# Will this change to a Trainium2 kernel pass its check?

The kernel runs 3 model parts in a row (granite350, mixerl, yuan) on the 8 cores of one Trainium2 chip. It is written with Tile and Bass and kept as a source tree under src/, which a build step joins into one file. The check builds it, runs it in the instruction-level simulator with the race detector on, and compares the outputs with a reference. The source before the change passes.

## The change

~~~diff
--- a/src/granite350/attention.py
+++ b/src/granite350/attention.py
@@ -11,22 +11,20 @@
     warm.keep(S, nc, k, 6, 12)
     ready, vx = keys.run(S, nc, k)
     k.attn = State(ready, vx)
-    for kv in range(2):
-        first(S, nc, k, kv)
+    for t in range(4):
+        scores.unit(S, nc, k, 0, t)
+    scores.rows(S, nc, k, 0)
     for kv in range(4):
-        scores.rows(S, nc, k, kv)
-        probs.head(S, nc, k, kv)
-        if kv < 2:
-            first(S, nc, k, kv + 2)
-        if kv == 2:
-            flip(S, nc, k, 0)
+        between = [lambda: None] * len(probs.PACKS)
+        if kv < 3:
+            between = [lambda t=t: scores.unit(S, nc, k, kv + 1, t) for t in range(4)] + [lambda: scores.rows(S, nc, k, kv + 1)]
+        elif kv == 3:
+            between[0] = lambda: flip(S, nc, k, 0)
+        probs.head(S, nc, k, kv, between)
     flip(S, nc, k, 1)
     S.leave(S.pe, m.kall, m.kT, m.qT, m.mrow, m.vx, m.mixN, c.ident, c.mask, c.maskT, c.zeros, *m.p)
     S.leave(S.act, m.kT, m.qT, *m.p)
     S.leave(S.dve, m.kT, m.mrow, m.mixN, m.mixT, m.small)
-def first(S, nc, k, kv):
-    for t in range(4):
-        scores.unit(S, nc, k, kv, t)
 def flip(S, nc, k, kp):
     m, c, st = k.g, k.consts, k.attn
     S.pe.wait(S.dve, st.max_done[15])
--- a/src/granite350/front.py
+++ b/src/granite350/front.py
@@ -5,9 +5,9 @@
 from src.granite350 import config as C
 from src.granite350 import plan, rope
 def load(S, nc, k):
-    for name, tile in (("x", k.g.x), ("cos", k.cos), ("sin", k.sin)):
-        rows = k.w[name].rearrange("(j c i) d -> j c i d", c=8, i=C.OWN)[:, bass.ds(k.pid_sp, 1), :, :]
-        nc.sync.dma_start(out=tile[:], in_=rows).then_inc(k.sems[name], 16)
+    for name, tile, eng, pid in (("x", k.g.x, nc.sync, k.pid_sp), ("cos", k.cos, nc.scalar, k.pid_act), ("sin", k.sin, nc.scalar, k.pid_act)):
+        rows = k.w[name].rearrange("(j c i) d -> j c i d", c=8, i=C.OWN)[:, bass.ds(pid, 1), :, :]
+        eng.dma_start(out=tile[:], in_=rows).then_inc(k.sems[name], 16)
         k.loaded[name] = (k.sems[name], S.loading(k.sems[name], tile))
 def run(S, nc, k):
     m, c, ar = k.g, k.consts, k.arena
--- a/src/granite350/plan.py
+++ b/src/granite350/plan.py
@@ -39,9 +39,9 @@
 def loads(stream, w):
     def rows(name, h, cols=slice(0, 1024)):
         return w[name].rearrange("(h p k) n -> p h k n", h=2, k=4)[:, h, :, cols]
-    def half(h, q):
-        return lambda t: t[:, q, 4 * h : 4 * h + 4, :]
-    kv = [(rows(n, h, slice(0, 256)), half(h, q)) for q, n in enumerate(("w_k", "w_v")) for h in range(2)]
+    kv = []
+    for q, n in enumerate(("w_k", "w_v")):
+        kv.append((w[n].rearrange("(h p k) n -> p h (k n)", h=2, k=4), lambda t, q=q: t[:, q].rearrange("p (h k) n -> p h (k n)", h=2)))
     stream.add("wkv", [128, 2, 8, 256], kv)
     for h in range(2):
         stream.add(f"w_q{h}", [128, 4, 1024], [(rows("w_q", h), lambda t: t[:])])
--- a/src/granite350/probs.py
+++ b/src/granite350/probs.py
@@ -6,13 +6,14 @@
     for b in pack:
         yield b, at, 4 - b // 2
         at += 128 * (4 - b // 2)
-def head(S, nc, k, kv):
+def head(S, nc, k, kv, between):
     st = k.attn
     S.pe.wait(S.act, st.rows_done[kv])
     for i, pack in enumerate(PACKS):
         _scores(S, nc, k, kv, pack)
         if i:
             _values(S, nc, k, kv, i - 1)
+        between[i]()
     _values(S, nc, k, kv, len(PACKS) - 1)
     _normalize(S, nc, k, kv)
 def _scores(S, nc, k, kv, pack):
--- a/src/granite350/query.py
+++ b/src/granite350/query.py
@@ -11,7 +11,7 @@
                 if h == 1 and i == 3:
                     k.q_done[n] = S.pe.mark(last)
     rotated = []
-    for n, (line, eng) in enumerate(((S.pool, nc.gpsimd), (S.dve, nc.vector))):
+    for n, (line, eng) in enumerate(((S.dve, nc.vector), (S.pool, nc.gpsimd))):
         half = slice(512 * n, 512 * n + 512)
         a, b = m.rope_a[:, half], m.rope_b[:, half]
         S.dve.wait(S.pe, k.q_done[n])
@@ -28,9 +28,8 @@
         line.wait(S.pe, t)
         src = bank[0:64, 0:512].rearrange("p (g j i) -> p g j i", g=4, i=16)
         emptied[kv % 2] = line.mark(copy(m.qT[0:64, kv].rearrange("p j g i -> p g j i"), src))
-    c.turn_rows(S, nc, ar.bank(4))
-    S.leave(S.pe, m.hT, m.qr, c.ident, c.raw, ar.pairs[0], ar.pairs[2], ar.pairs[3], *[k.stream.tiles[f"w_q{n}"] for n in range(2)])
-    S.leave(S.dve, m.rope_a, m.rope_b, m.qr, m.qT, m.small, c.gains, c.cols, k.cos, k.sin, ar.pairs[0], ar.pairs[2], ar.pairs[3])
+    S.leave(S.pe, m.hT, m.qr, c.ident, ar.pairs[0], ar.pairs[3], *[k.stream.tiles[f"w_q{n}"] for n in range(2)])
+    S.leave(S.dve, m.rope_a, m.rope_b, m.qr, m.qT, m.small, k.cos, k.sin, ar.pairs[0], ar.pairs[3])
     S.leave(S.act, m.qT, ar.pairs[3])
     S.leave(S.pool, m.qr, m.rope_a, m.rope_b)
 
--- a/src/mixerl/channels.py
+++ b/src/mixerl/channels.py
@@ -2,24 +2,24 @@
 from src.common.matmul import accumulate
 from src.common.types import ACT, BF
 from src.mixerl import config as C
-def norm(S, nc, k, group):
+NORM_BANKS = (4, 5, 6)
+def norm(S, nc, k, j):
     m, c, ar = k.m, k.consts, k.arena
-    k.hT_ready = []
-    for j in group:
-        h = norms.layernorm(S, nc, m.hj[j][:].rearrange("p (c f) -> p c f", c=8), m.x2full[:, :, j, :], m.small[:, 16 * j : 16 * j + 16], C.EPS, c.half[:])
-        S.pe.wait(S.dve, h)
-        out = ar.bank(j).bitcast(BF)
-        t = transpose.blocks(S, nc, c.ident, [out[:, 128 * i : 128 * i + 128] for i in range(8)], [m.hj[j][:].rearrange("p (q i) -> p i q", i=8)[:, i, :] for i in range(8)])
-        marks = []
-        for line, copy, a in ((S.act, nc.scalar.copy, 0), (S.dve, nc.vector.tensor_copy, 64)):
-            line.wait(S.pe, t)
-            marks.append((line, line.mark(copy(m.hT[a : a + 64, :, 128 * j : 128 * j + 128], out[a : a + 64, :].rearrange("p (i t) -> p i t", i=8)))))
-        k.hT_ready += marks
+    h = norms.layernorm(S, nc, m.hj[j][:].rearrange("p (c f) -> p c f", c=8), m.x2full[:, :, j, :], m.small[:, 16 * j : 16 * j + 16], C.EPS, c.half[:])
+    S.pe.wait(S.dve, h)
+    out = ar.bank(NORM_BANKS[j]).bitcast(BF)
+    t = transpose.blocks(S, nc, c.ident, [out[:, 128 * i : 128 * i + 128] for i in range(8)], [m.hj[j][:].rearrange("p (q i) -> p i q", i=8)[:, i, :] for i in range(8)])
+    k.hT_ready[j] = []
+    for line, copy, a in ((S.act, nc.scalar.copy, 0), (S.dve, nc.vector.tensor_copy, 64)):
+        line.wait(S.pe, t)
+        dst = m.hT[a : a + 64, :, 128 * j : 128 * j + 128]
+        k.hT_ready[j].append((line, line.mark(copy(dst, out[a : a + 64, :].rearrange("p (i t) -> p i t", i=8)))))
 def up(S, nc, k, group):
     m, ar = k.m, k.arena
     w = k.stream.need(S, S.pe, "m_up")
-    for mark in k.hT_ready:
-        S.pe.wait(*mark)
+    for j in group:
+        for mark in k.hT_ready[j]:
+            S.pe.wait(*mark)
     cols = slice(128 * group[0], 128 * group[-1] + 128)
     k.gelu_done = []
     for n in range(4):
@@ -32,6 +32,9 @@
     w = k.stream.need(S, S.pe, "m_down")
     for mark in k.gelu_done:
         S.pe.wait(S.act, mark)
+    for j in range(3):
+        for mark in k.hT_ready.get(j, ()):
+            S.pe.wait(*mark)
     for i, j in enumerate(group):
         for n in range(2):
             out = ar.bank(4 + 2 * i + n)
@@ -39,14 +42,26 @@
             line, copy = ((S.act, nc.scalar.copy), (S.dve, nc.vector.tensor_copy))[n]
             line.wait(S.pe, t)
             line.mark(copy(part[:, 4 * n : 4 * n + 4, i, :], out.rearrange("p (c f) -> p c f", c=4)))
-def run(S, nc, k, group, part):
-    m, c = k.m, k.consts
-    pairs = k.arena.pairs[0 : 2 + len(group)]
-    norm(S, nc, k, group)
+def first(S, nc, k):
+    m, c, ar = k.m, k.consts, k.arena
+    group = C.GROUPS[0]
+    k.hT_ready = {}
+    for j in group:
+        norm(S, nc, k, j)
     up(S, nc, k, group)
-    down(S, nc, k, group, part)
-    S.leave(S.pe, m.hT, m.gc, c.ident, k.stream.tiles["m_up"], k.stream.tiles["m_down"], *pairs, *[m.hj[j] for j in group])
-    S.leave(S.act, m.hT, m.gc, m.b_up, part, *pairs)
-    S.leave(S.dve, m.x2full, m.hT, m.small, part, *pairs, *[m.hj[j] for j in group])
+    norm(S, nc, k, 2)
+    down(S, nc, k, group, m.part[0])
+    S.leave(S.pe, m.hT, m.gc, c.ident, k.stream.tiles["m_up"], k.stream.tiles["m_down"], *ar.pairs, *m.hj)
+    S.leave(S.act, m.hT, m.gc, m.b_up, m.part[0], *ar.pairs)
+    S.leave(S.dve, m.x2full, m.hT, m.small, m.part[0], *ar.pairs, *m.hj)
     S.leave(S.pool, m.small, c.half)
+def second(S, nc, k):
+    m, ar = k.m, k.arena
+    group = C.GROUPS[1]
+    k.hT_ready = {j: [] for j in group}
+    up(S, nc, k, group)
+    down(S, nc, k, group, m.part[1])
+    S.leave(S.pe, m.hT, m.gc, k.stream.tiles["m_up"], k.stream.tiles["m_down"], *ar.pairs[0:3])
+    S.leave(S.act, m.gc, m.b_up, m.part[1], *ar.pairs[0:3])
+    S.leave(S.dve, m.part[1], ar.pairs[2])
 
--- a/src/schedule.py
+++ b/src/schedule.py
@@ -6,6 +6,7 @@
 from src.common.exchange import Exchange
 from src.common.section import Beats
 from src.common.stream import Stream
+from src.common import warm
 from src.common.types import BF
 from src.granite350 import attention, front, mixout, mlp, query
 from src.granite350 import config as granite_config
@@ -25,7 +26,7 @@
     k.w = {n.removeprefix("granite350_"): v for n, v in ins.items() if n.startswith("granite350_")}
     mw = {n.removeprefix("mixerl_"): v for n, v in ins.items() if n.startswith("mixerl_")}
     yw = {n.removeprefix("yuan_"): v for n, v in ins.items() if n.startswith("yuan_")}
-    k.pid_sp, k.pid_pool = nc.sync.partition_id(), nc.gpsimd.partition_id()
+    k.pid_sp, k.pid_act, k.pid_pool = (e.partition_id() for e in (nc.sync, nc.scalar, nc.gpsimd))
     k.g, k.m, k.y = granite_plan.tensors(ar), mixer_plan.tensors(ar), yuan_plan.tensors(ar)
     region = Region(ar, CONST, RECV)
     k.consts = c = Consts(region, granite_config.BIG)
@@ -55,13 +56,8 @@
         with k.beats.section("granite_front") as S:
             front.load(S, nc, k)
             k.loaded["gains"] = k.consts.load_gains(S, nc.scalar, k.sems["gains"], 0, 2)
-            k.stream.issue(S, "wkv")
-            k.consts.load_gains(S, nc.sync, k.sems["late"], 2, 4)
-            k.consts.load_rows(S, nc.sync, k.sems["rows"])
-            for tile, src in k.rows:
-                nc.sync.dma_start(out=tile[:], in_=src[:].unsqueeze(0).broadcast_to((128, 128))).then_inc(k.sems["own"], 16)
-                S.loading(k.sems["own"], tile)
             k.stream.issue(S, "w_q1")
+            late(S, nc, k)
             front.run(S, nc, k)
         sent = [ex.send(g.kall[:], g.kr[:], repeat="R (j i) f -> S (R i) j f", sizes={"i": 16})]
         sent.append(ex.send(g.vall[:], g.v[:], repeat="R (j i) f -> S (R i) j f", sizes={"i": 16}))
@@ -75,32 +71,31 @@
             mixout.run(S, nc, k)
             k.stream.issue(S, "m_tok", {"w_down3": k.wo_done})
             mlp.hidden(S, nc, k)
-            blocks = [k.gate_up_done[b, q] for b in range(2) for q in range(2) for _ in range(2)]
-            k.stream.issue(S, "y_in5", zip(("m_up", "m_down", "y_in0", "y_in1", "y_in2", "y_in3", "y_in4", "y_in5"), blocks))
             mlp.down(S, nc, k)
         early = slice(0, granite_config.EARLY)
         sent = [ex.send(m.xt[:], g.y0[early, :], rearrange="R (j i) (S f) -> S (R i) j f", sizes={"i": 16})]
         with k.beats.section("mixer_hand") as S:
-            k.stream.issue(S, "y_down1")
             hand.run(S, nc, k)
         sent.append(ex.send(m.ht[:], m.hn[early, :], rearrange="R (j i) (S f) -> S (R i) j f", sizes={"i": 16}))
+        with k.beats.section("mixer_columns") as S:
+            columns(S, nc, k)
+        ex.receive(*sent)
+        with k.beats.section("mixer_tokens") as S:
+            k.stream.pause(m.xt, m.ht)
+            k.stream.issue(S, "m_up")
+            tokens.run(S, nc, k)
+        sent = [ex.send(m.x2full[:].rearrange("p c j f -> p c (j f)"), m.x2b[:].rearrange("p j f -> p (j f)"), repeat="R p f -> S p R f")]
         with k.beats.section("mixer_fold") as S:
             fold.run(S, nc, k)
-            S.pool.mark(nc.gpsimd.tensor_copy(k.consts.ident32[:], k.consts.ident[:]))
-            S.leave(S.pool, k.consts.ident32, k.consts.ident)
         ex.receive(*sent)
-        with k.beats.section("mixer_tokens") as S:
-            tokens.run(S, nc, k)
-        sent = [ex.send(m.x2full[:].rearrange("p c j f -> p c (j f)"), m.x2b[:].rearrange("p j f -> p (j f)"), repeat="R p f -> S p R f")]
-        with k.beats.section("yuan_fold0") as S:
-            k.stream.issue(S, "y_down2")
-            yuan_fold.run(S, nc, k, range(0, 3))
-        ex.receive(*sent)
-        partial = []
-        for i, group in enumerate(mixer_config.GROUPS):
-            with k.beats.section(f"mixer_channels{i}") as S:
-                channels.run(S, nc, k, group, m.part[i])
-            partial.append(ex.send(flat(m.got[i]), flat(m.part[i], True), rearrange="R p (S f) -> S p R f"))
+        with k.beats.section("mixer_channels0") as S:
+            k.stream.pause(m.x2full)
+            k.stream.issue(S, "y_in3")
+            channels.first(S, nc, k)
+        partial = [ex.send(flat(m.got[0]), flat(m.part[0], True), rearrange="R p (S f) -> S p R f")]
+        with k.beats.section("mixer_channels1") as S:
+            channels.second(S, nc, k)
+        partial.append(ex.send(flat(m.got[1]), flat(m.part[1], True), rearrange="R p (S f) -> S p R f"))
         finished = []
         for i in range(2):
             ex.receive(partial[i])
@@ -108,8 +103,9 @@
                 output.run(S, nc, k, i)
             finished.append(ex.send(flat(m.y1[i]), m.y1o[i][:].rearrange("p j f -> p (j f)"), repeat="R p f -> S p R f"))
             if i == 0:
-                with k.beats.section("yuan_fold1") as S:
-                    yuan_fold.run(S, nc, k, range(3, 8))
+                with k.beats.section("yuan_fold0") as S:
+                    k.stream.issue(S, "y_down2")
+                    yuan_fold.run(S, nc, k, range(0, 8))
         ex.receive(finished[0])
         rest = [ex.send(y.y0[:], g.y0[:], repeat="R p f -> S p R f")]
         with k.beats.section("yuan_hidden") as S:
@@ -132,6 +128,21 @@
             last.append(ex.send(y.y2[t][:], y.out[t][:], repeat="R p f -> S p R f"))
         ex.receive(finished[1], *rest)
         store(nc, k, outs, last, ex)
+def columns(S, nc, k):
+    c = k.consts
+    c.turn_rows(S, nc, k.arena.bank(6))
+    S.pool.mark(nc.gpsimd.tensor_copy(c.ident32[:], c.ident[:]))
+    warm.keep(S, nc, k, 7, 28)
+    S.pe.mark(nc.tensor.matmul(k.arena.bank(7)[:, 0:128], lhsT=c.ident[:], rhs=c.ident[:], start=True, stop=True))
+    S.leave(S.pe, c.raw, c.ident, c.zeros, k.arena.pairs[3])
+    S.leave(S.dve, c.gains, c.cols, k.arena.pairs[3])
+    S.leave(S.pool, c.ident, c.ident32)
+def late(S, nc, k):
+    k.consts.load_gains(S, nc.sync, k.sems["late"], 2, 4)
+    k.consts.load_rows(S, nc.sync, k.sems["rows"])
+    for tile, src in k.rows:
+        nc.sync.dma_start(out=tile[:], in_=src[:].unsqueeze(0).broadcast_to((128, 128))).then_inc(k.sems["own"], 16)
+        S.loading(k.sems["own"], tile)
 def flat(tile, whole=False):
     return tile[:].rearrange("p c j f -> p (c j f)" if whole else "p c j f -> p c (j f)")
 def store(nc, k, outs, last, ex):
~~~

## Review

The change moves loads to another queue, reorders attention, splits the mixer channels and shifts stream issues. What order of sections, stream issues, exchanges and tile set-up do lines 1 to 80 of src/schedule.py give before the change?

~~~text
$ cat -n src/schedule.py | sed -n '1,80p'
1	from contextlib import ExitStack
2	from types import SimpleNamespace
3	import concourse.bass as bass
4	from src.common.arena import CONST, RECV, Arena, Region
5	from src.common.consts import Consts
6	from src.common.exchange import Exchange
7	from src.common.section import Beats
8	from src.common.stream import Stream
9	from src.common.types import BF
10	from src.granite350 import attention, front, mixout, mlp, query
11	from src.granite350 import config as granite_config
12	from src.granite350 import plan as granite_plan
13	from src.mixerl import channels, fold, hand, output, tokens
14	from src.mixerl import config as mixer_config
15	from src.mixerl import plan as mixer_plan
16	from src.yuan import fold as yuan_fold
17	from src.yuan import hidden
18	from src.yuan import norm as yuan_norm
19	from src.yuan import output as yuan_output
20	from src.yuan import plan as yuan_plan
21	def setup(tc, ins, stack):
22	    nc = tc.nc
23	    k = SimpleNamespace(loaded={}, gate_up_done={}, q_done={})
24	    k.arena = ar = Arena(nc, stack)
25	    k.w = {n.removeprefix("granite350_"): v for n, v in ins.items() if n.startswith("granite350_")}
26	    mw = {n.removeprefix("mixerl_"): v for n, v in ins.items() if n.startswith("mixerl_")}
27	    yw = {n.removeprefix("yuan_"): v for n, v in ins.items() if n.startswith("yuan_")}
28	    k.pid_sp, k.pid_pool = nc.sync.partition_id(), nc.gpsimd.partition_id()
29	    k.g, k.m, k.y = granite_plan.tensors(ar), mixer_plan.tensors(ar), yuan_plan.tensors(ar)
30	    region = Region(ar, CONST, RECV)
31	    k.consts = c = Consts(region, granite_config.BIG)
32	    k.cos, k.sin = region("cos", [128, 32], BF, 2), region("sin", [128, 32], BF, 2)
33	    k.g_t, k.b_t, k.b_dn = (region(n, [128, 128], BF, 2) for n in ("g_t", "b_t", "b_dn"))
34	    k.b_c16 = region("b_c16", [128, 8], BF, 2)
35	    k.rows = [(k.g_t, mw["g_t0"]), (k.b_t, mw["b_t0"]), (k.b_dn, mw["b_c0down"])]
36	    k.g_a, k.g_m = (c.gain(k.w[n], granite_plan.ORDER) for n in ("g_a", "g_m"))
37	    k.g_c, k.b_c = (c.gain(mw[n], "(p k) -> p k") for n in ("g_c0", "b_c0"))
38	    k.b_tu, k.b_td, k.b_up, k.g_y = (c.turned(v) for v in (mw["b_tu0"], mw["b_td0"], mw["b_c0up"], yw["g_m"]))
39	    k.ss1, k.r1, k.ss2, k.r2 = (k.g.small[:, i : i + 1] for i in range(4))
40	    k.stream = Stream(ar, tc)
41	    granite_plan.loads(k.stream, k.w)
42	    mixer_plan.loads(k.stream, mw)
43	    yuan_plan.loads(k.stream, yw)
44	    k.beats = Beats(tc)
45	    k.sems = {n: tc.alloc_semaphore(f"in_{n}") for n in ("x", "cos", "sin", "gains", "late", "rows", "own")}
46	    return k
47	def run(tc, ins, outs):
48	    nc = tc.nc
49	    with ExitStack() as stack:
50	        k = setup(tc, ins, stack)
51	        g, m, y = k.g, k.m, k.y
52	        buffers = [g.kall, g.vall, m.xt, m.ht, m.x2full, *m.got, *m.y1, *y.got, y.y0, *y.y2]
53	        stack.enter_context(tc.manual_schedule())
54	        ex = Exchange(tc, stack, buffers, 14)
55	        with k.beats.section("granite_front") as S:
56	            front.load(S, nc, k)
57	            k.loaded["gains"] = k.consts.load_gains(S, nc.scalar, k.sems["gains"], 0, 2)
58	            k.stream.issue(S, "wkv")
59	            k.consts.load_gains(S, nc.sync, k.sems["late"], 2, 4)
60	            k.consts.load_rows(S, nc.sync, k.sems["rows"])
61	            for tile, src in k.rows:
62	                nc.sync.dma_start(out=tile[:], in_=src[:].unsqueeze(0).broadcast_to((128, 128))).then_inc(k.sems["own"], 16)
63	                S.loading(k.sems["own"], tile)
64	            k.stream.issue(S, "w_q1")
65	            front.run(S, nc, k)
66	        sent = [ex.send(g.kall[:], g.kr[:], repeat="R (j i) f -> S (R i) j f", sizes={"i": 16})]
67	        sent.append(ex.send(g.vall[:], g.v[:], repeat="R (j i) f -> S (R i) j f", sizes={"i": 16}))
68	        with k.beats.section("granite_query") as S:
69	            query.run(S, nc, k)
70	        ex.receive(*sent)
71	        with k.beats.section("granite_body") as S:
72	            k.stream.pause(g.kall, g.vall)
73	            k.stream.issue(S, "w_down2")
74	            attention.run(S, nc, k)
75	            mixout.run(S, nc, k)
76	            k.stream.issue(S, "m_tok", {"w_down3": k.wo_done})
77	            mlp.hidden(S, nc, k)
78	            blocks = [k.gate_up_done[b, q] for b in range(2) for q in range(2) for _ in range(2)]
79	            k.stream.issue(S, "y_in5", zip(("m_up", "m_down", "y_in0", "y_in1", "y_in2", "y_in3", "y_in4", "y_in5"), blocks))
80	            mlp.down(S, nc, k)
~~~

The change adds calls of k.stream.pause and moves issues. What do issue, need, pause and add in src/common/stream.py do with queues, slots and semaphores?

~~~text
$ cat -n src/common/stream.py | sed -n '1,33p'
1	from src.common.arena import SLOT, SLOTS
2	from src.common.types import BF
3	RINGS = 16
4	class Stream:
5	    def __init__(self, arena, tc):
6	        self.nc, self.arena, self.n = tc.nc, arena, 0
7	        self.sems = [tc.alloc_semaphore(f"ring{i}") for i in range(RINGS)]
8	        self.plan, self.tiles, self.due = [], {}, {}
9	    def add(self, name, shape, parts):
10	        self.plan.append((name, shape, parts))
11	    def issue(self, S, upto, credits=()):
12	        credits = dict(credits)
13	        while True:
14	            name, shape, parts = self.plan[self.n]
15	            sem, slot = self.sems[self.n % RINGS], self.n % SLOTS
16	            tile = self.arena.place(name, shape, BF, SLOT * slot)
17	            if name in credits:
18	                self.nc.sync.wait_ge(S.pe.sem, credits[name])
19	            for src, part in parts:
20	                self.nc.sync.dma_start(out=part(tile), in_=src).then_inc(sem, 16)
21	            self.tiles[name] = tile
22	            self.due[name] = (S, sem, S.loading(sem, tile, 16 * len(parts)))
23	            self.n += 1
24	            if name == upto:
25	                return
26	    def pause(self, *buffers):
27	        self.nc.sync.keepalive_nop([self.nc.sync.lower_ap(b[:]) for b in buffers])
28	    def need(self, S, line, name):
29	        sect, sem, value = self.due[name]
30	        if sect is S and line.met.get(sem, 0) < value:
31	            line.eng.wait_ge(sem, value)
32	            line.met[sem] = value
33	        return self.tiles[name]
~~~

Streams place tiles at SLOT times n modulo SLOTS, issue on sync, use 16 ring semaphores, and need waits just inside the issuing section; pause hands its buffers to keepalive_nop on sync. src/common/section.py likely defines wait, mark, leave and loading. How does a section order its instructions with the sections before it?

~~~text
$ cat -n src/common/section.py | sed -n '1,43p'
1	class Line:
2	    def __init__(self, eng, sem):
3	        self.eng, self.sem, self.n, self.met = eng, sem, 0, {}
4	    def mark(self, inst):
5	        inst.then_inc(self.sem, 1)
6	        self.n += 1
7	        return self.n
8	    def settle(self, inst):
9	        self.wait(self, self.mark(inst))
10	        return self.n
11	    def wait(self, line, n):
12	        if n > self.met.get(line, 0):
13	            self.eng.wait_ge(line.sem, n)
14	            self.met[line] = n
15	class Section:
16	    def __init__(self, tc, sems, name):
17	        self.tc, self.name, self.done = tc, name, {}
18	        nc = tc.nc
19	        self.pe, self.act, self.dve, self.pool = (Line(e, s) for e, s in zip((nc.tensor, nc.scalar, nc.vector, nc.gpsimd), sems))
20	        self.loads = {}
21	    def __enter__(self):
22	        self.body = self.tc.tile_critical(name=self.name, done=self.done)
23	        self.body.__enter__()
24	        return self
25	    def __exit__(self, *exc):
26	        for line in (self.pe, self.act, self.dve, self.pool):
27	            if line.n:
28	                self.done.setdefault((line.sem, line.n), [])
29	        return self.body.__exit__(*exc)
30	    def leave(self, line, *tensors):
31	        if line.n:
32	            self.done.setdefault((line.sem, line.n), []).extend(t[:] for t in tensors)
33	    def loading(self, sem, tensor, count=16):
34	        self.loads[sem] = self.loads.get(sem, 0) + count
35	        self.done.setdefault((sem, self.loads[sem]), []).append(tensor[:])
36	        return self.loads[sem]
37	class Beats:
38	    def __init__(self, tc):
39	        self.tc, self.k = tc, 0
40	        self.sets = [[tc.alloc_semaphore(f"{e}{i}") for e in ("pe", "act", "dve", "pool")] for i in range(2)]
41	    def section(self, name):
42	        self.k += 1
43	        return Section(self.tc, self.sets[self.k % 2], name)
~~~

Section lines count marks from zero and hand done pairs to tile_critical. The change moves turn_rows and load_gains; what do those read, write and wait on in src/common/consts.py?

~~~text
$ cat -n src/common/consts.py | sed -n '1,60p'
1	import concourse.bass as bass
2	from src.common.types import ALU, BF, F32
3	class Consts:
4	    def __init__(self, region, big):
5	        self.big = big
6	        self.ident = region("ident", [128, 128], BF, 2)
7	        self.ident32 = region("ident32", [128, 128], F32, 4)
8	        self.tri = region("tri", [128, 128], BF, 2)
9	        self.maskT = region("maskT", [128, 2, 128], BF, 2)
10	        self.mask = region("mask", [128, 2, 128], BF, 2)
11	        self.half = region("half", [128, 1], F32, 4)
12	        self.zeros = region("zeros", [128, 256], BF, 2)
13	        self.raw = region("raw", [32, 128], BF, 2)
14	        self.gains = region("gains", [128, 32], BF, 2)
15	        self.cols = region("cols", [128, 64], F32, 4)
16	        self.gain_parts, self.row_parts = [], []
17	    def gain(self, src, order):
18	        i = len(self.gain_parts)
19	        self.gain_parts.append((self.gains[:, 8 * i : 8 * i + 8], src.rearrange(order, p=128, k=8 if "h" not in order else 4)))
20	        return self.cols[:, 8 * i : 8 * i + 8]
21	    def turned(self, src):
22	        at, n = sum(b - a for a, b, _ in self.row_parts), src.shape[0] // 128
23	        self.row_parts.append((at, at + n, src))
24	        return self.cols[:, 32 + at : 32 + at + n]
25	    def load_gains(self, S, eng, sem, a, b):
26	        for dst, src in self.gain_parts[a:b]:
27	            if len(src.shape) == 3:
28	                dst = dst.rearrange("p (h k) -> p h k", h=2)
29	            eng.dma_start(out=dst, in_=src).then_inc(sem, 16)
30	        return sem, S.loading(sem, self.gains, 16 * (b - a))
31	    def load_rows(self, S, eng, sem):
32	        for a, b, src in self.row_parts:
33	            eng.dma_start(out=self.raw[a:b, :], in_=src.rearrange("(k p) -> k p", p=128)).then_inc(sem, 16)
34	        return sem, S.loading(sem, self.raw, 16 * len(self.row_parts))
35	    def build(self, S, nc, pid):
36	        p, g, big = S.pool, nc.gpsimd, self.big
37	        p.settle(g.memset(self.ident[:], 0.0))
38	        ident = p.mark(g.affine_select(out=self.ident[:], in_=self.ident[:], compare_op=ALU.not_equal, fill=1.0, base=0, pattern=[[-1, 128]], channel_multiplier=1))
39	        g.memset(self.half[:], -0.5)
40	        g.memset(self.maskT[:, 0, :], 0.0)
41	        p.settle(g.memset(self.tri[:], 0.0))
42	        g.memset(self.maskT[:, 1, :], big)
43	        p.settle(g.affine_select(out=self.tri[:], in_=self.tri[:], compare_op=ALU.is_ge, fill=big, base=0, pattern=[[1, 128]], channel_multiplier=-1))
44	        own = self.tri[:, bass.ds(pid * 16, 16)].unsqueeze(1).broadcast_to((128, 4, 16))
45	        for b in range(2):
46	            mask = g.tensor_copy(self.maskT[:, b, 64 * b : 64 * b + 64].rearrange("p (g i) -> p g i", g=4), own)
47	        return ident, p.settle(mask)
48	    def turn_masks(self, S, nc, bank, mask):
49	        out = bank.bitcast(BF)[:, 0:256]
50	        S.pe.wait(S.pool, mask)
51	        for b in range(2):
52	            last = nc.tensor.transpose(out[:, 128 * b : 128 * b + 128], self.maskT[:, b, :], self.ident[:])
53	        S.dve.wait(S.pe, S.pe.mark(last))
54	        return S.dve.mark(nc.vector.tensor_copy(self.mask[:].rearrange("p b t -> p (b t)"), out))
55	    def turn_rows(self, S, nc, bank):
56	        n = self.row_parts[-1][1]
57	        out = bank.bitcast(BF)[:, 0:n]
58	        S.dve.wait(S.pe, S.pe.mark(nc.tensor.transpose(out, self.raw[0:n, :], self.ident[0:n, 0:n])))
59	        nc.vector.tensor_copy(self.cols[:, 16:32], self.gains[:, 16:32])
60	        return S.dve.mark(nc.vector.tensor_copy(self.cols[:, 32 : 32 + n], out))
~~~

The change splits the mixer channels. How do the channel sections in src/mixerl/channels.py use banks and marks before the change?

~~~text
$ cat -n src/mixerl/channels.py | sed -n '1,51p'
1	from src.common import norms, transpose
2	from src.common.matmul import accumulate
3	from src.common.types import ACT, BF
4	from src.mixerl import config as C
5	def norm(S, nc, k, group):
6	    m, c, ar = k.m, k.consts, k.arena
7	    k.hT_ready = []
8	    for j in group:
9	        h = norms.layernorm(S, nc, m.hj[j][:].rearrange("p (c f) -> p c f", c=8), m.x2full[:, :, j, :], m.small[:, 16 * j : 16 * j + 16], C.EPS, c.half[:])
10	        S.pe.wait(S.dve, h)
11	        out = ar.bank(j).bitcast(BF)
12	        t = transpose.blocks(S, nc, c.ident, [out[:, 128 * i : 128 * i + 128] for i in range(8)], [m.hj[j][:].rearrange("p (q i) -> p i q", i=8)[:, i, :] for i in range(8)])
13	        marks = []
14	        for line, copy, a in ((S.act, nc.scalar.copy, 0), (S.dve, nc.vector.tensor_copy, 64)):
15	            line.wait(S.pe, t)
16	            marks.append((line, line.mark(copy(m.hT[a : a + 64, :, 128 * j : 128 * j + 128], out[a : a + 64, :].rearrange("p (i t) -> p i t", i=8)))))
17	        k.hT_ready += marks
18	def up(S, nc, k, group):
19	    m, ar = k.m, k.arena
20	    w = k.stream.need(S, S.pe, "m_up")
21	    for mark in k.hT_ready:
22	        S.pe.wait(*mark)
23	    cols = slice(128 * group[0], 128 * group[-1] + 128)
24	    k.gelu_done = []
25	    for n in range(4):
26	        out = ar.bank(n)[:, 0 : 128 * len(group)]
27	        t = accumulate(S, nc, out, [(w[:, i, 128 * n : 128 * n + 128], m.hT[:, i, cols]) for i in range(8)])
28	        S.act.wait(S.pe, t)
29	        k.gelu_done.append(S.act.mark(nc.scalar.activation(m.gc[:, n, cols], out, ACT.Gelu_apprx_tanh, bias=m.b_up[:, n : n + 1])))
30	def down(S, nc, k, group, part):
31	    m, ar = k.m, k.arena
32	    w = k.stream.need(S, S.pe, "m_down")
33	    for mark in k.gelu_done:
34	        S.pe.wait(S.act, mark)
35	    for i, j in enumerate(group):
36	        for n in range(2):
37	            out = ar.bank(4 + 2 * i + n)
38	            t = accumulate(S, nc, out, [(m.gc[:, q, 128 * j : 128 * j + 128], w[:, q, 512 * n : 512 * n + 512]) for q in range(4)])
39	            line, copy = ((S.act, nc.scalar.copy), (S.dve, nc.vector.tensor_copy))[n]
40	            line.wait(S.pe, t)
41	            line.mark(copy(part[:, 4 * n : 4 * n + 4, i, :], out.rearrange("p (c f) -> p c f", c=4)))
42	def run(S, nc, k, group, part):
43	    m, c = k.m, k.consts
44	    pairs = k.arena.pairs[0 : 2 + len(group)]
45	    norm(S, nc, k, group)
46	    up(S, nc, k, group)
47	    down(S, nc, k, group, part)
48	    S.leave(S.pe, m.hT, m.gc, c.ident, k.stream.tiles["m_up"], k.stream.tiles["m_down"], *pairs, *[m.hj[j] for j in group])
49	    S.leave(S.act, m.hT, m.gc, m.b_up, part, *pairs)
50	    S.leave(S.dve, m.x2full, m.hT, m.small, part, *pairs, *[m.hj[j] for j in group])
51	    S.leave(S.pool, m.small, c.half)
~~~

The channel file before the change uses bank j for norm and banks 4 upwards for down. The tokens section now runs before fold. Which columns, weights, banks and waits does src/mixerl/tokens.py use?

~~~text
$ cat -n src/mixerl/tokens.py | sed -n '1,34p'
1	from src.common.types import ACT, ALU
2	def run(S, nc, k):
3	    m, ar = k.m, k.arena
4	    for vec, op in ((k.g_t, ALU.mult), (k.b_t, ALU.add)):
5	        t = S.dve.settle(nc.vector.tensor_tensor(m.ht[:], m.ht[:], vec[:].unsqueeze(1).broadcast_to((128, 3, 128)), op=op))
6	    S.pe.wait(S.dve, t)
7	    w = k.stream.need(S, S.pe, "m_tok")
8	    up, down = w[:, 0:1536].rearrange("p (k n) -> p k n", k=3), w[:, 1536:3072].rearrange("p (k n) -> p k n", k=4)
9	    gelu = []
10	    for n in range(4):
11	        out = ar.bank(n)[:, 0:128]
12	        for i in range(3):
13	            last = nc.tensor.matmul(out, lhsT=up[:, i, 128 * n : 128 * n + 128], rhs=m.ht[:, i, :], start=i == 0, stop=i == 2)
14	        S.act.wait(S.pe, S.pe.mark(last))
15	        gelu.append(S.act.mark(nc.scalar.activation(m.gt[:, n, :], out, ACT.Gelu_apprx_tanh, bias=k.b_tu[:, n : n + 1])))
16	    done = []
17	    for i in range(4):
18	        S.pe.wait(S.act, gelu[i])
19	        for j in range(3):
20	            last = nc.tensor.matmul(ar.bank(4 + j)[:, 0:128], lhsT=down[:, i, 128 * j : 128 * j + 128], rhs=m.gt[:, i, :], start=i == 0, stop=i == 3)
21	            if i == 3:
22	                done.append(S.pe.mark(last))
23	    for j in range(3):
24	        S.dve.wait(S.pe, done[j])
25	        last = nc.vector.scalar_tensor_tensor(m.x2b[:, j, :], ar.bank(4 + j)[:, 0:128], k.b_td[:, j : j + 1], m.xt[:, j, :], op0=ALU.add, op1=ALU.add)
26	    S.dve.mark(last)
27	    S.leave(S.dve, m.x2b)
28	    for j in range(3):
29	        last = nc.vector.scalar_tensor_tensor(m.x2[:, j, :], ar.bank(4 + j)[:, 0:128], k.b_td[:, j : j + 1], m.xt[:, j, :], op0=ALU.add, op1=ALU.add)
30	    S.dve.settle(last)
31	    S.dve.mark(nc.vector.tensor_tensor(m.x2[:], m.x2[:], k.b_dn[:].unsqueeze(1).broadcast_to((128, 3, 128)), op=ALU.add))
32	    S.leave(S.pe, w, m.ht, m.gt, *ar.pairs)
33	    S.leave(S.act, m.gt, k.consts.cols, *ar.pairs[0:2])
34	    S.leave(S.dve, m.ht, m.xt, m.x2, k.consts.cols, k.g_t, k.b_t, k.b_dn, *ar.pairs[2:4])
~~~

The lines showed the in-place write of m.ht by vector in src/mixerl/tokens.py line 5, and the change puts pause(m.xt, m.ht) on sync in that section. That pause against the write is an open hazard. Attention in the change interleaves scores.unit of the next head with the probs packs. Which banks, waits and done marks does src/granite350/probs.py hold?

~~~text
$ cat -n src/granite350/probs.py | sed -n '1,53p'
1	from src.common.types import ACT, ALU
2	from src.granite350 import config as C
3	PACKS = ((0,), (1,), (2, 6), (3, 7), (4, 5))
4	def spans(pack):
5	    at = 0
6	    for b in pack:
7	        yield b, at, 4 - b // 2
8	        at += 128 * (4 - b // 2)
9	def head(S, nc, k, kv):
10	    st = k.attn
11	    S.pe.wait(S.act, st.rows_done[kv])
12	    for i, pack in enumerate(PACKS):
13	        _scores(S, nc, k, kv, pack)
14	        if i:
15	            _values(S, nc, k, kv, i - 1)
16	    _values(S, nc, k, kv, len(PACKS) - 1)
17	    _normalize(S, nc, k, kv)
18	def _scores(S, nc, k, kv, pack):
19	    m, c, st = k.g, k.consts, k.attn
20	    q = st.packs
21	    bank = k.arena.bank(4 + q % 2)
22	    S.pe.wait(S.act, st.exp_done.get(q - 2, 0))
23	    for b, at, n in spans(pack):
24	        rhs = m.qT[0:65, kv, 2 * (b // 2) :].rearrange("p j g i -> p (j g i)")
25	        nc.tensor.matmul(bank[:, at : at + 128 * n], lhsT=m.kT[0:65, kv, b, :], rhs=rhs, start=True, stop=False)
26	        last = nc.tensor.matmul(bank[:, at : at + 128], lhsT=c.ident[:], rhs=c.maskT[:, b % 2, :], start=False, stop=True)
27	    S.act.wait(S.pe, S.pe.mark(last))
28	    S.act.wait(S.pe, st.values_done.get(q - 4, 0))
29	    st.exp_done[q] = S.act.mark(nc.scalar.activation(m.p[q % 4][:], bank, ACT.Exp, scale=C.SCORE_SCALE))
30	    st.packs += 1
31	def context(k, kv):
32	    return k.arena.bank(6 + kv % 2)[:, 0:260].rearrange("p (t e) -> p t e", t=4)
33	def _values(S, nc, k, kv, i):
34	    m, st = k.g, k.attn
35	    q = len(PACKS) * kv + i
36	    out = context(k, kv)
37	    S.pe.wait(S.pool, st.vx_ready)
38	    S.pe.wait(S.act, st.exp_done[q])
39	    for b, at, n in spans(PACKS[i]):
40	        for t in range(4 - n, 4):
41	            a = at + 128 * (t - 4 + n)
42	            first, end = b + t == 0, i == len(PACKS) - 1 and (b, t) == (5, 3)
43	            last = nc.tensor.matmul(out[:, t, :], lhsT=m.p[q % 4][:, a : a + 128], rhs=m.vx[:, b, kv, :], start=first, stop=end)
44	    st.values_done[q] = S.pe.mark(last)
45	def _normalize(S, nc, k, kv):
46	    m, st = k.g, k.attn
47	    out = context(k, kv)
48	    S.dve.wait(S.pe, st.values_done[len(PACKS) * kv + len(PACKS) - 1])
49	    inv = m.small[:, 48 + 4 * (kv % 2) : 52 + 4 * (kv % 2)]
50	    S.dve.settle(nc.vector.reciprocal(inv, out[:, :, 64]))
51	    mul = nc.vector.tensor_tensor(m.mixN[:, kv // 2, :, kv % 2, :], out[:, :, 0:64], inv.unsqueeze(2).broadcast_to((128, 4, 64)), op=ALU.mult)
52	    st.normed[kv] = S.dve.mark(mul)
53	    st.bank_free[kv + 2] = (S.dve, st.normed[kv])
~~~

The interleaving turns on what scores.unit and scores.rows wait for and write. Which banks, tiles and marks does src/granite350/scores.py use?

~~~text
$ cat -n src/granite350/scores.py | sed -n '1,27p'
1	from src.common.types import ALU, AX
2	def unit(S, nc, k, kv, t):
3	    m, c, st = k.g, k.consts, k.attn
4	    u = 4 * kv + t
5	    pair, n = k.arena.pairs[u % 2], 256 * (t + 1)
6	    S.pe.wait(S.dve, st.max_done.get(u - 2, 0))
7	    S.pe.wait(*st.keys_ready[kv])
8	    lhsT = m.qT[0:64, kv, 2 * t : 2 * t + 2].rearrange("p j g i -> p (j g i)")
9	    keys = m.kT[0:64, kv].rearrange("p b t -> p (b t)")
10	    for a in range(0, n, 512):
11	        b = min(a + 512, n)
12	        nc.tensor.matmul(pair[:, a:b], lhsT=lhsT, rhs=keys[:, a:b], start=True, stop=b < n)
13	    diag = pair[:, 256 * t : n]
14	    last = nc.tensor.matmul(diag, lhsT=c.ident[:], rhs=c.mask[:].rearrange("p b t -> p (b t)"), start=False, stop=True)
15	    S.dve.wait(S.pe, S.pe.mark(last))
16	    inst = nc.vector.tensor_reduce(m.mrow[:, u : u + 1], pair[:, 0:n], axis=AX.X, op=ALU.max, negate=True)
17	    st.max_done[u] = S.dve.mark(inst)
18	def rows(S, nc, k, kv):
19	    m, c, st = k.g, k.consts, k.attn
20	    out = k.arena.bank(6 + kv % 2)[0:1, :]
21	    S.pe.wait(*st.bank_free.get(kv, (S.dve, 0)))
22	    S.pe.wait(S.dve, st.max_done[4 * kv + 3])
23	    for t in range(4):
24	        u = 4 * kv + t
25	        last = nc.tensor.matmul(out[:, 128 * t : 128 * t + 128], lhsT=m.mrow[:, u : u + 1], rhs=c.ident[:], start=True, stop=True)
26	    S.act.wait(S.pe, S.pe.mark(last))
27	    st.rows_done[kv] = S.act.mark(nc.scalar.copy(m.qT[64:65, kv].rearrange("p j g i -> p (j g i)"), out))
~~~

Old attention ran eight units, waiting for keys_ready of heads 0 and 1, before rows(0) touched bank 6; the change runs four. Which banks does src/granite350/keys.py fill, and who empties them before rows and packs use banks 4 to 7?

~~~text
$ cat -n src/granite350/keys.py | sed -n '1,16p'
1	from src.common import transpose
2	from src.common.types import BF
3	def run(S, nc, k):
4	    m, c, ar = k.g, k.consts, k.arena
5	    ready = {}
6	    for kp in range(2):
7	        bank = ar.bank(4 + kp).bitcast(BF)
8	        srcs = [m.kall[:, b, 128 * kp : 128 * kp + 128] for b in range(8)]
9	        t = transpose.blocks(S, nc, c.ident, [bank[:, 128 * b : 128 * b + 128] for b in range(8)], srcs)
10	        S.act.wait(S.pe, t)
11	        ready[2 * kp] = (S.act, S.act.mark(nc.scalar.copy(m.kT[0:64, 2 * kp].rearrange("p b t -> p (b t)"), bank[0:64, :])))
12	        S.dve.wait(S.pe, t)
13	        ready[2 * kp + 1] = (S.dve, S.dve.mark(nc.vector.tensor_copy(m.kT[0:64, 2 * kp + 1].rearrange("p b t -> p (b t)"), bank[64:128, :])))
14	    vx = S.pool.mark(nc.gpsimd.tensor_copy(m.vx[:, :, :, 0:64], m.vall[:].rearrange("p j (k e) -> p j k e", k=4)))
15	    S.leave(S.pool, m.vx, m.vall)
16	    return ready, vx
~~~

Keys fill banks 4 and 5; scores line 22 makes the tensor engine wait for vector mark max_done[3], later than ready[3], and probs line 11 makes it wait for scalar mark rows_done[0], later than ready[2], so the packs stay ordered. m_up, m_down and y_in0 to y_in5 leave granite_body, where they had credits from gate_up_done. Which weight tiles and banks does src/granite350/mlp.py name in its leaves?

~~~text
$ cat -n src/granite350/mlp.py | sed -n '1,70p'
1	from src.common import transpose
2	from src.common.matmul import accumulate
3	from src.common.types import ACT, ALU, BF
4	from src.granite350 import config as C
5	def hidden(S, nc, k):
6	    k.hid_ready, k.hidT_ready, k.flip_done, k.silu_done = {}, {}, {}, {}
7	    for b in range(2):
8	        S.pe.wait(S.dve, k.x1_ready if b else 0)
9	        for q, name in enumerate(("w_gate", "w_up")):
10	            marks = _products(S, nc, k, b, q, name)
11	            k.gate_up_done[b, q] = S.pe.n
12	            for n in range(2):
13	                (_silu, _product)[q](S, nc, k, 2 * b + n, marks[n])
14	            if (b, q) == (1, 0):
15	                flip(S, nc, k, 0)
16	                flip(S, nc, k, 1)
17	def _products(S, nc, k, b, q, name):
18	    m, marks = k.g, []
19	    for h in range(2):
20	        w = k.stream.need(S, S.pe, f"{name}{b}{h}")
21	        S.pe.wait(S.dve, k.x1T_ready[h])
22	        for n in range(2):
23	            out = k.arena.bank(4 * b + 2 * q + n)
24	            marks.append(accumulate(S, nc, out, [(m.x1T[:, 4 * h + i, :], w[:, i, 512 * n : 512 * n + 512]) for i in range(4)], first=h == 0, last=h == 1))
25	    return marks[2:]
26	def _silu(S, nc, k, f, mark):
27	    m = k.g
28	    S.act.wait(S.pe, mark)
29	    S.act.wait(S.pool, k.r2_ready)
30	    S.act.wait(S.dve, k.hid_ready.get(f - 2, 0))
31	    bank = k.arena.bank(4 * (f // 2) + f % 2)
32	    k.silu_done[f] = S.act.mark(nc.scalar.activation(m.sg[f % 2][:], bank, ACT.Silu, scale=k.r2))
33	def _product(S, nc, k, f, mark):
34	    m = k.g
35	    S.dve.wait(S.pe, mark)
36	    S.dve.wait(S.act, k.silu_done[f])
37	    S.dve.wait(S.pe, k.flip_done.get(f - 2, 0))
38	    bank = k.arena.bank(4 * (f // 2) + 2 + f % 2)
39	    k.hid_ready[f] = S.dve.mark(nc.vector.scalar_tensor_tensor(m.hid[f % 2][:], bank, k.r2, m.sg[f % 2][:], op0=ALU.mult, op1=ALU.mult))
40	def flip(S, nc, k, f):
41	    m, c = k.g, k.consts
42	    out = k.arena.bank(f).bitcast(BF)
43	    S.pe.wait(S.dve, k.hid_ready[f])
44	    S.pe.wait(S.act, k.silu_done[f])
45	    units = m.hid[f % 2][:].rearrange("p (c i) -> p i c", i=4)
46	    k.flip_done[f] = transpose.blocks(S, nc, c.ident, [out[:, 128 * i : 128 * i + 128] for i in range(4)], [units[:, i, :] for i in range(4)])
47	    line, copy = ((S.act, nc.scalar.copy), (S.dve, nc.vector.tensor_copy))[f % 2]
48	    line.wait(S.pe, k.flip_done[f])
49	    k.hidT_ready[f] = (line, line.mark(copy(m.hidT[:, f].rearrange("p k t -> p (k t)"), out[:, 0:512])))
50	def down(S, nc, k):
51	    m, ar = k.g, k.arena
52	    S.pe.wait(S.act, k.silu_done[3])
53	    for f in range(4):
54	        if f == 1:
55	            flip(S, nc, k, 2)
56	        w = k.stream.need(S, S.pe, f"w_down{f}")
57	        S.pe.wait(*k.hidT_ready[f])
58	        for i in range(4):
59	            if (f, i) == (1, 2):
60	                flip(S, nc, k, 3)
61	            for n in range(2):
62	                last = nc.tensor.matmul(ar.bank(4 + n), lhsT=m.hidT[:, f, i, :], rhs=w[:, i, 512 * n : 512 * n + 512], start=f + i == 0, stop=f == 3 and i == 3)
63	                if f == 3 and i == 3:
64	                    half = slice(512 * n, 512 * n + 512)
65	                    S.dve.wait(S.pe, S.pe.mark(last))
66	                    S.dve.mark(nc.vector.scalar_tensor_tensor(m.y0[:, half], ar.bank(4 + n), C.RESIDUAL, m.x1[:, half], op0=ALU.mult, op1=ALU.add))
67	    names = [f"{w}{b}{h}" for w in ("w_gate", "w_up") for b in range(2) for h in range(2)] + [f"w_down{f}" for f in range(4)]
68	    S.leave(S.pe, m.x1T, m.hidT, *m.hid, *[k.stream.tiles[n] for n in names], *ar.pairs)
69	    S.leave(S.dve, m.x1, m.x1T, m.y0, m.hidT, m.small, *m.hid, *m.sg, *ar.pairs)
70	    S.leave(S.act, m.hidT, m.small, *m.sg, *ar.pairs)
~~~

src/granite350/mlp.py lines 67 and 68 leave all gate, up and down tiles. Columns 16 and above of cols are now filled in mixer_columns, after mixer_hand. Which lines in src read those columns or call need?

~~~text
$ grep -rnE 'k\.(g_c|b_c|b_tu|b_td|b_up|g_y)\b|ident32\[|stream\.(need|tiles)|wo_done|cols\b.*leave|leave.*cols|nc.tensor.matmul.*zeros|def layernorm|g_t\b|def rsqrt' src
src/schedule.py:33:    k.g_t, k.b_t, k.b_dn = (region(n, [128, 128], BF, 2) for n in ("g_t", "b_t", "b_dn"))
src/schedule.py:35:    k.rows = [(k.g_t, mw["g_t0"]), (k.b_t, mw["b_t0"]), (k.b_dn, mw["b_c0down"])]
src/schedule.py:37:    k.g_c, k.b_c = (c.gain(mw[n], "(p k) -> p k") for n in ("g_c0", "b_c0"))
src/schedule.py:38:    k.b_tu, k.b_td, k.b_up, k.g_y = (c.turned(v) for v in (mw["b_tu0"], mw["b_td0"], mw["b_c0up"], yw["g_m"]))
src/schedule.py:76:            k.stream.issue(S, "m_tok", {"w_down3": k.wo_done})
src/schedule.py:89:            S.pool.mark(nc.gpsimd.tensor_copy(k.consts.ident32[:], k.consts.ident[:]))
src/common/warm.py:3:        nc.tensor.matmul(k.arena.bank(bank)[:, 0:256], lhsT=k.consts.ident[:], rhs=k.consts.zeros[:], start=True, stop=True)
src/common/norms.py:4:def rsqrt(S, nc, out, in_, scale, eps, half):
src/common/norms.py:13:def layernorm(S, nc, out, src, stats, eps, half):
src/granite350/query.py:7:        wq = k.stream.need(S, S.pe, f"w_q{h}")
src/granite350/query.py:32:    S.leave(S.pe, m.hT, m.qr, c.ident, c.raw, ar.pairs[0], ar.pairs[2], ar.pairs[3], *[k.stream.tiles[f"w_q{n}"] for n in range(2)])
src/granite350/query.py:33:    S.leave(S.dve, m.rope_a, m.rope_b, m.qr, m.qT, m.small, c.gains, c.cols, k.cos, k.sin, ar.pairs[0], ar.pairs[2], ar.pairs[3])
src/granite350/mlp.py:20:        w = k.stream.need(S, S.pe, f"{name}{b}{h}")
src/granite350/mlp.py:56:        w = k.stream.need(S, S.pe, f"w_down{f}")
src/granite350/mlp.py:68:    S.leave(S.pe, m.x1T, m.hidT, *m.hid, *[k.stream.tiles[n] for n in names], *ar.pairs)
src/granite350/front.py:39:    wkv = k.stream.need(S, S.pe, "wkv")
src/granite350/front.py:58:    S.leave(S.dve, m.hT, m.kr, m.rope_a, m.rope_b, m.vx, m.small, c.cols, c.gains, c.mask, c.zeros, k.cos, k.sin, *ar.pairs[0:3])
src/granite350/mixout.py:10:            wo = k.stream.need(S, S.pe, f"w_o{kp}")
src/granite350/mixout.py:16:    k.wo_done = done[1]
src/granite350/mixout.py:39:    S.leave(S.pe, m.mixT, m.x1b, *[k.stream.tiles[f"w_o{n}"] for n in range(2)])
src/granite350/mixout.py:40:    S.leave(S.dve, m.x, m.x1, m.x1b, c.cols)
src/mixerl/tokens.py:4:    for vec, op in ((k.g_t, ALU.mult), (k.b_t, ALU.add)):
src/mixerl/tokens.py:7:    w = k.stream.need(S, S.pe, "m_tok")
src/mixerl/tokens.py:15:        gelu.append(S.act.mark(nc.scalar.activation(m.gt[:, n, :], out, ACT.Gelu_apprx_tanh, bias=k.b_tu[:, n : n + 1])))
src/mixerl/tokens.py:25:        last = nc.vector.scalar_tensor_tensor(m.x2b[:, j, :], ar.bank(4 + j)[:, 0:128], k.b_td[:, j : j + 1], m.xt[:, j, :], op0=ALU.add, op1=ALU.add)
src/mixerl/tokens.py:29:        last = nc.vector.scalar_tensor_tensor(m.x2[:, j, :], ar.bank(4 + j)[:, 0:128], k.b_td[:, j : j + 1], m.xt[:, j, :], op0=ALU.add, op1=ALU.add)
src/mixerl/tokens.py:33:    S.leave(S.act, m.gt, k.consts.cols, *ar.pairs[0:2])
src/mixerl/tokens.py:34:    S.leave(S.dve, m.ht, m.xt, m.x2, k.consts.cols, k.g_t, k.b_t, k.b_dn, *ar.pairs[2:4])
src/mixerl/channels.py:20:    w = k.stream.need(S, S.pe, "m_up")
src/mixerl/channels.py:32:    w = k.stream.need(S, S.pe, "m_down")
src/mixerl/channels.py:48:    S.leave(S.pe, m.hT, m.gc, c.ident, k.stream.tiles["m_up"], k.stream.tiles["m_down"], *pairs, *[m.hj[j] for j in group])
src/mixerl/fold.py:4:    w = k.stream.need(S, S.pe, "m_up")
src/mixerl/fold.py:5:    bias = S.dve.mark(nc.vector.tensor_copy(k.b_c16[:], k.b_c))
src/mixerl/fold.py:12:    nc.vector.tensor_tensor(m.b_up[:], out, k.b_up, op=ALU.add)
src/mixerl/fold.py:14:        last = nc.vector.tensor_scalar(w[:, i, :], w[:, i, :], k.g_c[:, i : i + 1], None, op0=ALU.mult)
src/mixerl/fold.py:17:    S.leave(S.dve, w, k.b_c16, m.b_up, k.consts.cols, ar.pairs[3])
src/yuan/norm.py:27:        p = nc.tensor.transpose(out[:, 128 * t : 128 * t + 128], m.rt[:, t, :], c.ident32[:])
src/yuan/fold.py:4:        w = k.stream.need(S, S.act, f"y_in{i}")
src/yuan/fold.py:7:        t = S.act.mark(nc.scalar.activation(second, second, ACT.Copy, scale=k.g_y[:, 8 + i : 9 + i]))
src/yuan/fold.py:8:        k.stream.need(S, S.dve, f"y_in{i}")
(46 lines in all)
~~~

The columns are read in tokens, fold and yuan/fold.py, all behind mixer_columns, and yuan/fold.py lines 4 and 8 call need on scalar and vector. The vector write of m.ht and the sync pause lie in one body without a shared wait. What the race detector does with the operands of keepalive_nop stays open, as do mixout, hand, rope and most of yuan/fold.py. Does the check on the changed kernel find an unordered access, or does it pass?

## Verdict

1. The change moves loads between queues, interleaves attention, fills late columns in mixer_columns, runs tokens before fold, issues weights later and splits the channel code.
2. Attention: keys.py fills banks 4 and 5. On the tensor engine, scores.py line 22 waits for max_done[3] and probs.py line 11 for rows_done[0], the mark of the scalar copy; these marks follow both key copies. Line 6 guards pairs 0 and 1, bank_free guards rows(2) and rows(3), and flip waits for max_done[15].
3. Weights: the credits of m_up and the y_in tiles are gone, but mlp.py lines 67 and 68 leave the gate, up and down tiles, so Tile orders the reuse at section edges. Waits in other sections come from the listed load counts.
4. Columns: the printed readers in tokens.py, fold.py and yuan/fold.py follow mixer_columns, whose leave lists cols.
5. Channels: norm uses banks 4, 5 and 6 and up uses 0 to 3. down now waits for hT_ready of tiles 0, 1 and 2, so banks 4 to 6 are empty before its matmuls. second lists the tensors it uses.
6. wkv has two parts, and stream.py line 22 counts 16 for each, so the wait is 32.
7. Open and heaviest: pause(m.xt, m.ht) on sync lies beside vector's write of m.ht in tokens.py line 5 with no wait between. A nop likely moves no data, so a reported race is unlikely. mixout, hand and rope were not read. The kernel likely passes.

Forecast: passes.

## The check

~~~text
tile_stack_granite350_mixerl_yuan.py: 37 modules, 1152 lines
Relative error of output 0 in the simulator: 1.509e-03
Relative error of output 1 in the simulator: 3.780e-03
Relative error of output 2 in the simulator: 4.883e-03
1 passed
~~~

## What the pass rests on

The changed kernel passes with relative errors of 1.509e-03, 3.780e-03 and 4.883e-03, so the pause beside the write of m.ht brought no report. The new waits in down for the third norm are the candidate. Which exact lines hold them, and does another wait on the tensor engine order bank 6?

~~~text
$ cat -n src/mixerl/channels.py | sed -n '1,67p'
1	from src.common import norms, transpose
2	from src.common.matmul import accumulate
3	from src.common.types import ACT, BF
4	from src.mixerl import config as C
5	NORM_BANKS = (4, 5, 6)
6	def norm(S, nc, k, j):
7	    m, c, ar = k.m, k.consts, k.arena
8	    h = norms.layernorm(S, nc, m.hj[j][:].rearrange("p (c f) -> p c f", c=8), m.x2full[:, :, j, :], m.small[:, 16 * j : 16 * j + 16], C.EPS, c.half[:])
9	    S.pe.wait(S.dve, h)
10	    out = ar.bank(NORM_BANKS[j]).bitcast(BF)
11	    t = transpose.blocks(S, nc, c.ident, [out[:, 128 * i : 128 * i + 128] for i in range(8)], [m.hj[j][:].rearrange("p (q i) -> p i q", i=8)[:, i, :] for i in range(8)])
12	    k.hT_ready[j] = []
13	    for line, copy, a in ((S.act, nc.scalar.copy, 0), (S.dve, nc.vector.tensor_copy, 64)):
14	        line.wait(S.pe, t)
15	        dst = m.hT[a : a + 64, :, 128 * j : 128 * j + 128]
16	        k.hT_ready[j].append((line, line.mark(copy(dst, out[a : a + 64, :].rearrange("p (i t) -> p i t", i=8)))))
17	def up(S, nc, k, group):
18	    m, ar = k.m, k.arena
19	    w = k.stream.need(S, S.pe, "m_up")
20	    for j in group:
21	        for mark in k.hT_ready[j]:
22	            S.pe.wait(*mark)
23	    cols = slice(128 * group[0], 128 * group[-1] + 128)
24	    k.gelu_done = []
25	    for n in range(4):
26	        out = ar.bank(n)[:, 0 : 128 * len(group)]
27	        t = accumulate(S, nc, out, [(w[:, i, 128 * n : 128 * n + 128], m.hT[:, i, cols]) for i in range(8)])
28	        S.act.wait(S.pe, t)
29	        k.gelu_done.append(S.act.mark(nc.scalar.activation(m.gc[:, n, cols], out, ACT.Gelu_apprx_tanh, bias=m.b_up[:, n : n + 1])))
30	def down(S, nc, k, group, part):
31	    m, ar = k.m, k.arena
32	    w = k.stream.need(S, S.pe, "m_down")
33	    for mark in k.gelu_done:
34	        S.pe.wait(S.act, mark)
35	    for j in range(3):
36	        for mark in k.hT_ready.get(j, ()):
37	            S.pe.wait(*mark)
38	    for i, j in enumerate(group):
39	        for n in range(2):
40	            out = ar.bank(4 + 2 * i + n)
41	            t = accumulate(S, nc, out, [(m.gc[:, q, 128 * j : 128 * j + 128], w[:, q, 512 * n : 512 * n + 512]) for q in range(4)])
42	            line, copy = ((S.act, nc.scalar.copy), (S.dve, nc.vector.tensor_copy))[n]
43	            line.wait(S.pe, t)
44	            line.mark(copy(part[:, 4 * n : 4 * n + 4, i, :], out.rearrange("p (c f) -> p c f", c=4)))
45	def first(S, nc, k):
46	    m, c, ar = k.m, k.consts, k.arena
47	    group = C.GROUPS[0]
48	    k.hT_ready = {}
49	    for j in group:
50	        norm(S, nc, k, j)
51	    up(S, nc, k, group)
52	    norm(S, nc, k, 2)
53	    down(S, nc, k, group, m.part[0])
54	    S.leave(S.pe, m.hT, m.gc, c.ident, k.stream.tiles["m_up"], k.stream.tiles["m_down"], *ar.pairs, *m.hj)
55	    S.leave(S.act, m.hT, m.gc, m.b_up, m.part[0], *ar.pairs)
56	    S.leave(S.dve, m.x2full, m.hT, m.small, m.part[0], *ar.pairs, *m.hj)
57	    S.leave(S.pool, m.small, c.half)
58	def second(S, nc, k):
59	    m, ar = k.m, k.arena
60	    group = C.GROUPS[1]
61	    k.hT_ready = {j: [] for j in group}
62	    up(S, nc, k, group)
63	    down(S, nc, k, group, m.part[1])
64	    S.leave(S.pe, m.hT, m.gc, k.stream.tiles["m_up"], k.stream.tiles["m_down"], *ar.pairs[0:3])
65	    S.leave(S.act, m.gc, m.b_up, m.part[1], *ar.pairs[0:3])
66	    S.leave(S.dve, m.part[1], ar.pairs[2])
~~~

Lines 35 to 37 make the tensor engine wait for both copies of the third norm, and no other wait of the printed down does: lines 33 and 34 cover gelu marks, which precede that scalar copy. With the range cut to two, what does the check report for the matmul into bank 6?

The loop in down makes the tensor engine wait for the scalar and vector copies out of bank 6, which norm(2) filled after up. down then writes bank 4 + 2 * 1 + 0 = 6 with group index 1. Waiting for tiles 0 and 1 alone adds nothing, since up has met those marks, and the gelu marks lie before the third scalar copy. Without the wait the matmul into bank 6 is unordered with both reads of the transposed tile, so the race detector should report a data race on pair3.

~~~diff
--- a/src/mixerl/channels.py
+++ b/src/mixerl/channels.py
@@ -32,7 +32,7 @@
     w = k.stream.need(S, S.pe, "m_down")
     for mark in k.gelu_done:
         S.pe.wait(S.act, mark)
-    for j in range(3):
+    for j in range(2):
         for mark in k.hT_ready.get(j, ()):
             S.pe.wait(*mark)
     for i, j in enumerate(group):
~~~

PSUM bank conflict: the build should succeed, and the run should stop with a PsumBankConflict on pair3 in mixer_channels0, between the matmul of down at line 41 and a copy of norm at line 16.

~~~text
tile_stack_granite350_mixerl_yuan.py: 37 modules, 1152 lines
E   concourse.bass_interp.WorkerRaceCondition: Worker process crashed during simulation: 1 (exit code 1), 2 (exit code 1), 3 (exit code 1), 4 (exit code 1), 5 (exit code 1), 6 (exit code 1), 7 (exit code 1), 8 (exit code 1)
E   Worker 1 raised bass_rust.PsumBankConflict: PSUM bank conflict (core 0): PE WRITE(pair3) and the earlier Activation READ(pair3) both use PSUM bank 6, partitions 0-31, and nothing orders them: the earlier instruction is Activation instruction #54 and engine PE is only synchronized with Activation instructions through #53. Two engines may not access one 2048-byte PSUM bank within the same 32-partition quadrant at the same time, reads included and whether or not their bytes overlap (here partitions 0-63 on Activation and 0-127 on PE): the bank is one single-ported RAM per partition and the hardware does not arbitrate. On trn2 the NEFF runs to completion and NRT reports TRAINIUM_NC_ERROR_TYPE_PSUM_COLLISION (NRT_EXEC_COMPLETED_WITH_ERR, code 1004), a colliding read can return corrupted data and a colliding Activation or DVE write is mostly dropped; measured for every pairing of a PE write, an Activation read or write and a DVE read or write in one block, clean across quadrants and across banks. Order the two with a semaphore wait, or put them on different banks. (neuron-cc's schedule
E   Prior Instruction I-1374 : ACT TensorCopy wait:S[pe0]>=20 out=[dt.bfloat16@timed_kernel/m_hT_134_set+256:[[3072, 64], [384, 8], [1, 128]]] in=[dt.bfloat16@pair3_set:[[2048, 64], [1, 1024]]]  update:S[act0]++1 layer=timed_kernel
E   Current Instruction I-1394 :  PE Matmult out=[dt.float32@pair3_set:[[1024, 128], [1, 512]]] in=[dt.bfloat16@timed_kernel/m_down_1243_set:[[4096, 128], [1, 512]], dt.bfloat16@timed_kernel/m_gc_135_set+128:[[1536, 128], [1, 128]]] start_tensor_calc=True stop_tensor_calc=False tile_size=(128, 128) tile_position=(0, 0)  layer=timed_kernel
E   Prior READ AP: PhysicalAccessPattern(ap=[[2048, 64], [1, 1024]], offset=0, dtype=dt.bfloat16, dynamic_ap_info=None, memref='pair3', memsetref='pair3_set', shape_register=None, bass_ap=None)
E   Current WRITE AP: PhysicalAccessPattern(ap=[[1024, 128], [1, 512]], offset=0, dtype=dt.float32, dynamic_ap_info=None, memref='pair3', memsetref='pair3_set', shape_register=None, bass_ap=None)
E   Prior Instruction Traceback:
E     File "test_sim_stack_granite350_mixerl_yuan.py", line 1161, in test_tile_stack_granite350_mixerl_yuan
E       _rtest()
E     File "test_sim_stack_granite350_mixerl_yuan.py", line 867, in test_tile_stack_granite350_mixerl_yuan
E       _ret = tile_stack_granite350_mixerl_yuan_kernel(tc, ins, outs)
E     File "src/main.py:10, in tile_stack_granite350_mixerl_yuan_kernel
E       schedule__run(tc, ins, outs)
E     File "src/schedule.py:94, in schedule__run
E       mixerl_channels__first(S, nc, k)
E     File "src/mixerl/channels.py:52, in mixerl_channels__first
E       mixerl_channels__norm(S, nc, k, 2)
E     File "src/mixerl/channels.py:16, in mixerl_channels__norm
E       k.hT_ready[j].append((line, line.mark(copy(dst, out[a : a + 64, :].rearrange("p (i t) -> p i t", i=8)))))
E   Current Instruction Traceback:
E     File "test_sim_stack_granite350_mixerl_yuan.py", line 1161, in test_tile_stack_granite350_mixerl_yuan
E       _rtest()
E     File "test_sim_stack_granite350_mixerl_yuan.py", line 867, in test_tile_stack_granite350_mixerl_yuan
E       _ret = tile_stack_granite350_mixerl_yuan_kernel(tc, ins, outs)
E     File "src/main.py:10, in tile_stack_granite350_mixerl_yuan_kernel
E       schedule__run(tc, ins, outs)
E     File "src/schedule.py:94, in schedule__run
E       mixerl_channels__first(S, nc, k)
E     File "src/mixerl/channels.py:53, in mixerl_channels__first
E       mixerl_channels__down(S, nc, k, group, m.part[0])
E     File "src/mixerl/channels.py:41, in mixerl_channels__down
E       t = common_matmul__accumulate(S, nc, out, [(m.gc[:, q, 128 * j : 128 * j + 128], w[:, q, 512 * n : 512 * n + 512]) for q in range(4)])
E     File "src/common/matmul.py:4, in common_matmul__accumulate
E       inst = nc.tensor.matmul(out, lhsT=lhsT, rhs=rhs, start=first and i == 0, stop=last and i == n - 1)
E   (The other workers' errors are in this exception's `raised`, and on stderr.)
1 failed
~~~

## Why

In the changed src/mixerl/channels.py, first calls norm(2) between up and down. Its transposes fill bank 6 of pair3, which down later overwrites with a matmul. Lines 35 to 37 of down make the tensor engine wait for the hT_ready marks of the scalar and vector copies out of that bank. With range(3) cut to range(2), the run failed with WorkerRaceCondition: worker 1 raised PsumBankConflict between the matmul at line 41 and the scalar copy at line 16, PE being synchronized with Activation instructions through #53 while the copy is #54. The runs do not isolate the vector copy's wait, nor the changes to attention, loads and section order.

Where the tensor engine waited for the norm copies before a matmul reused their bank, the check passed; without the third tile's waits, it failed.

Read before the verdict: src/schedule.py:1-80, src/common/stream.py:1-33, src/common/section.py:1-43, src/common/consts.py:1-60, src/mixerl/channels.py:1-51, src/mixerl/tokens.py:1-34, src/granite350/probs.py:1-53, src/granite350/scores.py:1-27, src/granite350/keys.py:1-16, src/granite350/mlp.py:1-70.
